# Will this change to a Trainium2 kernel pass its check?

The kernel runs 3 model parts in a row (sdxl, openelm, qwen317) on the 8 cores of one Trainium2 chip. It is written with Tile and Bass and kept as a source tree under src/, which a build step joins into one file. The check builds it, runs it in the instruction-level simulator with the race detector on, and compares the outputs with a reference. The source before the change passes.

## The change

~~~diff
--- a/src/common/linear.py
+++ b/src/common/linear.py
@@ -1,5 +1,6 @@
 def chain(nc, out, pairs, first=True):
     pairs = list(pairs)
     for n, (lhsT, rhs) in enumerate(pairs):
-        nc.tensor.matmul(out, lhsT, rhs, start=first and n == 0, stop=n == len(pairs) - 1)
+        made = nc.tensor.matmul(out, lhsT, rhs, start=first and n == 0, stop=n == len(pairs) - 1)
+    return made
 
--- a/src/common/mlp.py
+++ b/src/common/mlp.py
@@ -23,7 +23,4 @@
         chain(k.nc, ps[:], ((lhs(mt), rhs(c, mt)) for mt in range(mts)))
         k.copy(engines[c % len(engines)], out, ps[:])
         yield
-def run(work):
-    for _ in work:
-        pass
 
--- /dev/null
+++ b/src/common/pipeline.py
@@ -0,0 +1,44 @@
+from src.common.core import ALU, P
+from src.common.linear import chain
+class Sems:
+    def __init__(self, k):
+        self.pe, self.act, self.dve = (k.tc.alloc_semaphore(f"pipeline_{n}") for n in ("pe", "act", "dve"))
+def hidden(k, banks, hid, tokens, kts, rhs, weight, mts, act, acts, bias=None):
+    nc, sems, n_mt, depth = k.nc, k.sems, len(mts), len(k.arena.banks[banks])
+    ps = [k.bank(banks, [P, tokens]) for _ in range(depth)]
+    done = {(sems.pe, 2 * n_mt): [], (sems.act, n_mt): [*acts[:n_mt]], (sems.dve, n_mt): [hid, *ps]}
+    with k.tc.tile_critical(name="mlp_hidden", done=done):
+        for i in range(2 * n_mt):
+            which, mt = divmod(i, n_mt)
+            bank, cols = ps[i % depth], slice(mts[mt], mts[mt] + P)
+            if i >= depth:
+                last = i - depth
+                nc.tensor.wait_ge(*((sems.act, last + 1) if last < n_mt else (sems.dve, last - n_mt + 1)))
+            chain(nc, bank[:], ((weight(which, n, cols), rhs(n)) for n in range(kts))).then_inc(sems.pe, 1)
+            engine = (nc.scalar, nc.vector)[which]
+            engine.wait_ge(sems.pe, i + 1)
+            if which == 0:
+                kw = {} if bias is None else {"bias": bias[0][:, mt : mt + 1]}
+                nc.scalar.activation(acts[mt][:], bank[:], act, **kw).then_inc(sems.act, 1)
+                continue
+            nc.vector.wait_ge(sems.act, mt + 1)
+            if bias is None:
+                made = nc.vector.tensor_mul(hid[:, mt, :], bank[:], acts[mt][:])
+            else:
+                made = nc.vector.scalar_tensor_tensor(out=hid[:, mt, :], in0=bank[:], scalar=bias[1][:, mt : mt + 1], in1=acts[mt][:], op0=ALU.add, op1=ALU.mult)
+            made.then_inc(sems.dve, 1)
+def down(k, banks, part, outs, lhs, rhs, mts, cols):
+    nc, sems, depth = k.nc, k.sems, len(k.arena.banks[banks])
+    ps = [k.bank(banks, [P, cols]) for _ in range(depth)]
+    half = len(outs) // 2
+    done = {(sems.pe, len(outs)): [], (sems.act, len(outs) - half): [part, *ps[0::2]], (sems.dve, half): [part, *ps[1::2]]}
+    with k.tc.tile_critical(name="mlp_down", done=done):
+        for c, out in enumerate(outs):
+            bank = ps[c % depth]
+            if c >= depth:
+                nc.tensor.wait_ge((sems.act, sems.dve)[c % 2], (c - depth) // 2 + 1)
+            chain(nc, bank[:], ((lhs(mt), rhs(c, mt)) for mt in range(mts))).then_inc(sems.pe, 1)
+            (nc.scalar, nc.vector)[c % 2].wait_ge(sems.pe, c + 1)
+            copy = (nc.scalar.copy, nc.vector.tensor_copy)[c % 2]
+            copy(out, bank[:]).then_inc((sems.act, sems.dve)[c % 2], 1)
+
--- a/src/openelm/ffn.py
+++ b/src/openelm/ffn.py
@@ -1,15 +1,27 @@
-from src.common import mlp
+from src.common import mlp, pipeline
 from src.common.core import ACT, P
 from src.common.linear import chain
 from src.openelm import config as cfg
-def work(k, half, banks):
+def parts(k, half):
     hT, hid, part = k.tile("o_h2T_all"), k.tile(f"o_hid{half}"), k.tile(f"o_part{half}")
     rhs = lambda n: hT[:, :, 32 * n + 16 * half : 32 * n + 16 * half + 16]
     weight = lambda i, n, cols: k.tile(f"o_w{('gate', 'up')[i]}{n % 4 // 2}")[:, n % 2, n // 4, cols]
     down = lambda c, mt: k.tile(f"o_wdown{c // 2}")[:, mt, cfg.PIECE * (c % 2) : cfg.PIECE * (c % 2 + 1)]
     acts = [k.tile(f"o_act{n}") for n in range(4)]
-    yield from mlp.hidden(k, banks, hid, P, cfg.KT, rhs, weight, cfg.MTS, ACT.Silu, acts)
-    yield from mlp.down(k, banks, [part[:, j, :] for j in range(4)], lambda mt: hid[:, mt, :], down, 4, cfg.PIECE)
+    first = (hid, P, cfg.KT, rhs, weight, cfg.MTS, ACT.Silu, acts)
+    return first, ([part[:, j, :] for j in range(4)], lambda mt: hid[:, mt, :], down, 4, cfg.PIECE)
+def critical(k, half, banks):
+    first, second = parts(k, half)
+    pipeline.hidden(k, banks, *first)
+    pipeline.down(k, banks, k.tile(f"o_part{half}"), *second)
+    send_parts(k, half)
+def background(k, half, banks):
+    first, second = parts(k, half)
+    yield from mlp.hidden(k, banks, *first)
+    yield from mlp.down(k, banks, *second)
+    send_parts(k, half)
+def send_parts(k, half):
+    part = k.tile(f"o_part{half}")
     k.exchange.scatter(f"o_part_all{half}", part[:], "R (S q) j c -> S (j q) R c", dst=k.tile(f"o_part_all{half}")[0:64, :, :], hold="arrived" if half == 0 else None)
 def total(k, half, group):
     ps, got = k.bank(group, [P, cfg.PIECE]), k.tile(f"o_part_all{half}")
--- a/src/qwen317/ffn.py
+++ b/src/qwen317/ffn.py
@@ -1,4 +1,4 @@
-from src.common import mlp
+from src.common import pipeline
 from src.common.core import ACT, P
 from src.common.linear import chain
 from src.qwen317 import config as cfg
@@ -9,13 +9,10 @@
     hT, hid, part = k.tile("q_hT_all"), k.tile("q_hid"), k.tile("q_part")
     rhs = lambda n: hT[:, :, 16 * n : 16 * n + 16]
     acts = [k.tile(f"q_act{n}") for n in range(6)]
-    work = mlp.hidden(k, "mm", hid, P, cfg.KT, rhs, lambda i, n, cols: weight(k, i, n, cols), cfg.MTS, ACT.Silu, acts)
     meanwhile()
-    mlp.run(work)
-    ps = [k.bank("mm", [P, 512]) for _ in range(4)]
-    for c in range(4):
-        chain(k.nc, ps[c][:], ((hid[:, mt, :], k.tile(f"q_wdown{c // 2}")[:, mt, c % 2 * 512 : c % 2 * 512 + 512]) for mt in range(6)))
-        k.copy("av"[c % 2], part[:, c, :], ps[c][:])
+    pipeline.hidden(k, "mm", hid, P, cfg.KT, rhs, lambda i, n, cols: weight(k, i, n, cols), cfg.MTS, ACT.Silu, acts)
+    down = lambda c, mt: k.tile(f"q_wdown{c // 2}")[:, mt, c % 2 * 512 : c % 2 * 512 + 512]
+    pipeline.down(k, "mm", part, [part[:, c, :] for c in range(4)], lambda mt: hid[:, mt, :], down, len(cfg.MTS), 512)
     src = part[:].rearrange("p c n -> p (c n)").rearrange("p (j n) -> p j n", n=cfg.PIECE)
     k.exchange.scatter("q_part_all", src, "R (S q) j c -> S (j q) R c")
 def finish(k):
--- a/src/schedule.py
+++ b/src/schedule.py
@@ -2,8 +2,8 @@
 from src.common.arena import Arena
 from src.common.core import Core
 from src.common.exchange import Exchange
-from src.common.mlp import run
 from src.common.order import Filler, warm
+from src.common.pipeline import Sems
 from src.common.stages import AT
 from src.common.stream import Stream
 from src.openelm import attn as o_attn
@@ -80,9 +80,7 @@
     k.arena.set_banks(tr=(0, 1), mm=(4, 5, 2, 3), wide=(6,), stat=(7,), warm=(7,))
     y1 = ffn.begin(k, 1, "wide")
     warm(k, 12)
-    run(ffn.hidden(k, 1, "mm"))
-    run(ffn.down(k, 1, "mm"))
-    ffn.send_parts(k, 1)
+    ffn.critical(k, 1, "mm")
     resume(k, "s_red1")
     k.arena.set_banks(tr=(0, 1), mm=(2, 3, 6), bg=(4, 5), wide=(6, 3), acc=(7,), stat=(7,), warm=(7,))
     k.filler.add(ffn.background(k, 0, "bg"))
@@ -111,10 +109,10 @@
     k.exchange.open(["o_part_all0", "o_part_all1", "q_hT_all", "s_part_all0", "s_y_all1"], held=2)
     ffn.send_out(k, 1)
     k.exchange.zero(LAST)
-    run(o_ffn.work(k, 0, "mm"))
+    o_ffn.critical(k, 0, "mm")
     ffn.send_parts(k, 0)
     k.stream.gate(k.exchange.sent)
-    k.filler.add(o_ffn.work(k, 1, "bg"))
+    k.filler.add(o_ffn.background(k, 1, "bg"))
     k.filler.take(8)
     at(k, "o_red0")
     o_ffn.total(k, 0, "wide")
@@ -144,7 +142,7 @@
         k.arena = Arena(sbuf, psum, REGIONS + o_plan.REGIONS + q_plan.REGIONS)
         loads = {**load.weights(k), **o_load.weights(k), **q_load.weights(k)}
         k.stream = Stream(k, [(name, loads[name]) for name in LOADS])
-        k.exchange, k.filler = Exchange(k), Filler()
+        k.exchange, k.filler, k.sems = Exchange(k), Filler(), Sems(k)
         sdxl(k)
         openelm(k)
         qwen(k)
--- a/src/sdxl/ffn.py
+++ b/src/sdxl/ffn.py
@@ -1,4 +1,4 @@
-from src.common import mlp
+from src.common import mlp, pipeline
 from src.common.core import ACT, BF16, P
 from src.common.linear import chain
 from src.common.norms import layer_norm_pair
@@ -22,18 +22,22 @@
         k.nc.vector.tensor_mul(view(tmp[:]), turn[:, :, :, par, :], view(gain))
         k.nc.vector.tensor_add(own[:], tmp[:], bias)
         k.exchange.gather(f"s_h3T_all{par}", own[:].rearrange("p k n -> p (k n)"), "R p c -> S p R c", hold="arrived" if par == 1 else None)
-def hidden(k, par, banks):
+def hidden(k, par):
     hT, hid, bias = k.tile(f"s_h3T_all{par}"), k.tile(f"s_hid{par}"), (column(k, "sdxl_b_gate"), column(k, "sdxl_b_up"))
     rhs = lambda n: hT[:, :, n * 32 : (n + 1) * 32].rearrange("p r (h q) -> p h r q", h=2)
     weight = lambda i, n, cols: k.tile(f"s_w{('gate', 'up')[i]}{n % 2}")[:, n // 2, cols]
     acts = [k.tile(f"s_act{n}") for n in range(5)]
-    yield from mlp.hidden(k, banks, hid, 256, cfg.KT, rhs, weight, range(0, cfg.HID, P), ACT.Gelu_apprx_tanh, acts, bias)
-def down(k, par, banks):
+    return hid, 256, cfg.KT, rhs, weight, range(0, cfg.HID, P), ACT.Gelu_apprx_tanh, acts, bias
+def down(k, par, half):
     hid, part = k.tile(f"s_hid{par}"), k.tile(f"s_part{par}")
+    lhs = lambda mt: hid[:, mt, half * P : (half + 1) * P]
+    rhs = lambda c, mt: k.tile(f"s_wdown{c // 2}")[:, mt, c % 2 * 320 : c % 2 * 320 + 320]
+    return [part[:, j, half, :] for j in range(4)], lhs, rhs, cfg.HT, cfg.QUARTER
+def critical(k, par, banks):
+    pipeline.hidden(k, banks, *hidden(k, par))
     for half in range(2):
-        lhs = lambda mt: hid[:, mt, half * P : (half + 1) * P]
-        rhs = lambda c, mt: k.tile(f"s_wdown{c // 2}")[:, mt, c % 2 * 320 : c % 2 * 320 + 320]
-        yield from mlp.down(k, banks, [part[:, j, half, :] for j in range(4)], lhs, rhs, cfg.HT, cfg.QUARTER)
+        pipeline.down(k, banks, k.tile(f"s_part{par}"), *down(k, par, half))
+    send_parts(k, par)
 def send_parts(k, par):
     part = k.tile(f"s_part{par}")
     k.exchange.scatter(f"s_part_all{par}", part[:].rearrange("p j h c -> p (j h) c"), "R (S q) a c -> S (a q) R c", hold="arrived" if par == 1 else None)
@@ -58,6 +62,7 @@
             at = 32 * j4 + 16 * half
             k.nc.sync.dma_start(out=rows[par, half, :, :, j4 * 320 : (j4 + 1) * 320], in_=every[at : at + 16, :, :])
 def background(k, par, banks):
-    yield from hidden(k, par, banks)
-    yield from down(k, par, banks)
+    yield from mlp.hidden(k, banks, *hidden(k, par))
+    for half in range(2):
+        yield from mlp.down(k, banks, *down(k, par, half))
 
~~~

## Review

Nothing has been printed yet beyond the change itself, which moves the MLP hidden and down products, except those of the background work, into tile_critical blocks with hand-made semaphores. How does src/schedule.py set the banks and order around each changed stage?

~~~text
$ cat -n src/schedule.py | sed -n '72,151p'
72	    crossattn.queries(k)
73	    at(k, "s_cattn")
74	    crossattn.attend(k)
75	    at(k, "s_co")
76	    oproj.cross_out(k)
77	    at(k, "s_ln3")
78	    ffn.norm_and_gather(k)
79	    resume(k, "s_ffn1")
80	    k.arena.set_banks(tr=(0, 1), mm=(4, 5, 2, 3), wide=(6,), stat=(7,), warm=(7,))
81	    y1 = ffn.begin(k, 1, "wide")
82	    warm(k, 12)
83	    run(ffn.hidden(k, 1, "mm"))
84	    run(ffn.down(k, 1, "mm"))
85	    ffn.send_parts(k, 1)
86	    resume(k, "s_red1")
87	    k.arena.set_banks(tr=(0, 1), mm=(2, 3, 6), bg=(4, 5), wide=(6, 3), acc=(7,), stat=(7,), warm=(7,))
88	    k.filler.add(ffn.background(k, 0, "bg"))
89	    k.filler.take(4)
90	    warm(k, 8)
91	    ffn.reduce(k, 1, y1)
92	def openelm(k):
93	    k.exchange.open(["o_kvT_all", "o_h2T_all"], held=2)
94	    k.arena.now = AT["o_in"]
95	    o_load.pad(k)
96	    k.stream.pump()
97	    k.nc.gpsimd.memset(k.tile("o_V")[:, :, :, 64:65], 1.0)
98	    o_inputs.run(k)
99	    at(k, "o_qkv")
100	    o_qkv.run(k)
101	    at(k, "o_kv")
102	    o_qkv.share_kv(k)
103	    resume(k, "o_attn")
104	    k.exchange.zero(["s_y_all1"])
105	    o_attn.attend(k)
106	    at(k, "o_wo")
107	    o_attn.project(k)
108	    k.filler.drain()
109	    warm(k, 14)
110	    resume(k, "o_ffn0")
111	    k.exchange.open(["o_part_all0", "o_part_all1", "q_hT_all", "s_part_all0", "s_y_all1"], held=2)
112	    ffn.send_out(k, 1)
113	    k.exchange.zero(LAST)
114	    run(o_ffn.work(k, 0, "mm"))
115	    ffn.send_parts(k, 0)
116	    k.stream.gate(k.exchange.sent)
117	    k.filler.add(o_ffn.work(k, 1, "bg"))
118	    k.filler.take(8)
119	    at(k, "o_red0")
120	    o_ffn.total(k, 0, "wide")
121	    at(k, "q_in")
122	    q_inputs.run(k)
123	    q_inputs.residual(k)
124	    ffn.reduce(k, 0, ffn.begin(k, 0, "wide"))
125	    k.filler.drain()
126	    k.exchange.open(["q_part_all", *LAST], held=0)
127	def qwen(k):
128	    resume(k, "q_ffn")
129	    k.arena.set_banks(tr=(0, 1), mm=(2, 3, 6, 7), bg=(4, 5), wide=(0, 1), warm=(4,))
130	    q_ffn.run(k, lambda: (ffn.send_out(k, 0), k.exchange.to_first("o_y_all0", k.tile("o_y0")[:])))
131	    o_ffn.total(k, 1, "bg")
132	    warm(k, 18)
133	    k.exchange.to_first("o_y_all1", k.tile("o_y1")[:])
134	    for par in (1, 0):
135	        ffn.store(k, par)
136	    o_ffn.store(k, 0)
137	    at(k, "q_out")
138	    q_ffn.finish(k)
139	    q_ffn.store(k)
140	    o_ffn.store(k, 1)
141	def run_all(tc, ins, outs):
142	    k = Core(tc, ins, outs)
143	    with tc.sbuf_pool(name="arena", bufs=1) as sbuf, tc.psum_pool(name="banks", bufs=1) as psum, tc.manual_schedule():
144	        k.arena = Arena(sbuf, psum, REGIONS + o_plan.REGIONS + q_plan.REGIONS)
145	        loads = {**load.weights(k), **o_load.weights(k), **q_load.weights(k)}
146	        k.stream = Stream(k, [(name, loads[name]) for name in LOADS])
147	        k.exchange, k.filler = Exchange(k), Filler()
148	        sdxl(k)
149	        openelm(k)
150	        qwen(k)
151	        k.exchange.close()
~~~

The schedule showed mm=(2, 3, 6) at src/schedule.py line 87, so depth may be 3 where pipeline.down indexes its wait by c % 2. How does the arena hand out PSUM banks and SBUF tiles, and what does k.bank make?

~~~text
$ cat -n src/common/arena.py | sed -n '1,56p'
1	from concourse import mybir
2	from src.common.stages import ORDER
3	SBUF_BYTES = 191 * 1024
4	BANKS = 8
5	BANK_BYTES = 2048
6	SIZES = {mybir.dt.float32: 4, mybir.dt.bfloat16: 2}
7	class Region:
8	    def __init__(self, name, shape, dtype, first, last, load=None):
9	        self.name, self.shape, self.dtype, self.first, self.last, self.offset = name, shape, dtype, first, last, None
10	        self.load = first if load is None else load
11	        size = SIZES[dtype]
12	        for n in shape[1:]:
13	            size *= n
14	        self.bytes = -(-size // 32) * 32
15	    def meets(self, other):
16	        return self.first <= other.last and other.first <= self.last
17	WEIGHTS = [(1, 1), (1, 0.5), (0.5, 0.5), (2, 1), (1, 2), (0, 1), (1, 0), (0.25, 0.5), (0.5, 1)]
18	def pack(regions, capacity=SBUF_BYTES):
19	    for n, (a, b) in enumerate(WEIGHTS):
20	        try:
21	            return place(sorted(regions, key=lambda r: -(r.bytes**a) * (r.last - r.first + 1) ** b), capacity)
22	        except MemoryError as e:
23	            if n == len(WEIGHTS) - 1:
24	                raise e
25	def place(regions, capacity):
26	    placed = []
27	    for r in regions:
28	        busy = sorted((o.offset, o.offset + o.bytes) for o in placed if o.meets(r))
29	        at = 0
30	        for lo, hi in busy:
31	            if at + r.bytes <= lo:
32	                break
33	            at = max(at, hi)
34	        if at + r.bytes > capacity:
35	            raise MemoryError(f"no room for {r.name} ({r.bytes} bytes, stages {r.first} to {r.last}) at {at}")
36	        r.offset = at
37	        placed.append(r)
38	    return {r.name: r for r in regions}
39	class Arena:
40	    def __init__(self, sbuf, psum, regions):
41	        self.sbuf, self.psum, self.regions, self.now, self.serial = sbuf, psum, pack(regions), 0, 0
42	        self.banks, self.turn = {}, {}
43	    def check(self, name):
44	        r = self.regions[name]
45	        assert r.first <= self.now <= r.last, f"{name} is planned for {ORDER[r.first]} to {ORDER[r.last]}, not {ORDER[self.now]}"
46	    def tile(self, name):
47	        r = self.regions[name]
48	        return self.sbuf.tile(list(r.shape), r.dtype, name=name, offset=r.offset)
49	    def set_banks(self, **groups):
50	        self.banks, self.turn = groups, dict.fromkeys(groups, 0)
51	    def bank(self, group, shape, dtype=mybir.dt.float32):
52	        choice = self.banks[group]
53	        first = choice[self.turn[group] % len(choice)]
54	        self.turn[group] += 1
55	        self.serial += 1
56	        return self.psum.tile(list(shape), dtype, name=f"{group}_{self.serial}", offset=first * BANK_BYTES)
~~~

arena.bank places a new tile at the bank's offset. Open hazards: a bank overwrite with the wrong semaphore, weights not in done, and semaphores reused across blocks. The change relies on the done argument of tile_critical, whose meaning nothing printed so far has shown. Which pages of docs describe tile_critical and its semaphores?

~~~text
$ grep -rnE 'tile_critical|critical' docs
(library or docs, not printed)
~~~

The grep of docs pointed to docs/trainium-docs/programming-models/02-tile.md lines 118 to 155 on critical sections. What must done list, and does the section reset or base its semaphores?

~~~text
$ cat -n docs/trainium-docs/programming-models/02-tile.md | sed -n '114,178p'
(library or docs, not printed)
~~~

By the page, with done, the listed values count from the section's entry, an omitted tensor that the context writes keeps the drains, and the order of the body's instructions among themselves is left to the kernel. The change alters src/common/mlp.py. How did the old generator choose engines, acts tiles and banks, and what order did it trace?

~~~text
$ cat -n src/common/mlp.py | sed -n '1,28p'
1	from src.common.core import ALU, P
2	from src.common.linear import chain
3	def hidden(k, banks, hid, tokens, kts, rhs, weight, mts, act, acts, bias=None):
4	    nc = k.nc
5	    for mt, at in enumerate(mts):
6	        gate, kw = k.bank(banks, [P, tokens]), {}
7	        chain(nc, gate[:], ((weight(0, n, slice(at, at + P)), rhs(n)) for n in range(kts)))
8	        if bias is not None:
9	            kw["bias"] = bias[0][:, mt : mt + 1]
10	        nc.scalar.activation(acts[mt][:], gate[:], act, **kw)
11	        yield
12	    for mt, at in enumerate(mts):
13	        up = k.bank(banks, [P, tokens])
14	        chain(nc, up[:], ((weight(1, n, slice(at, at + P)), rhs(n)) for n in range(kts)))
15	        if bias is None:
16	            nc.vector.tensor_mul(hid[:, mt, :], up[:], acts[mt][:])
17	        else:
18	            nc.vector.scalar_tensor_tensor(out=hid[:, mt, :], in0=up[:], scalar=bias[1][:, mt : mt + 1], in1=acts[mt][:], op0=ALU.add, op1=ALU.mult)
19	        yield
20	def down(k, banks, outs, lhs, rhs, mts, cols, engines="av"):
21	    for c, out in enumerate(outs):
22	        ps = k.bank(banks, [P, cols])
23	        chain(k.nc, ps[:], ((lhs(mt), rhs(c, mt)) for mt in range(mts)))
24	        k.copy(engines[c % len(engines)], out, ps[:])
25	        yield
26	def run(work):
27	    for _ in work:
28	        pass
~~~

mlp.py left bank order to Tile. In-body order is now the kernel's own, so chunk 3 of pipeline.down at depth 3 is a hazard: ps[0] is reused while the wait names dve, yet chunk 0 is copied under act. How does the simulator's race detector judge two accesses: by happens-before order or by observed time?

~~~text
$ grep -rnE 'race detector|race_detect|happens.before|vector clock' docs
(library or docs, not printed)
~~~

The schedule lines read so far are 72 to 151, with set_banks at lines 80, 87 and 129. The change splits the OpenELM work into critical and background parts. Which outs, tiles and column width does src/openelm/ffn.py give to the down product?

~~~text
$ cat -n src/openelm/ffn.py | sed -n '1,22p'
1	from src.common import mlp
2	from src.common.core import ACT, P
3	from src.common.linear import chain
4	from src.openelm import config as cfg
5	def work(k, half, banks):
6	    hT, hid, part = k.tile("o_h2T_all"), k.tile(f"o_hid{half}"), k.tile(f"o_part{half}")
7	    rhs = lambda n: hT[:, :, 32 * n + 16 * half : 32 * n + 16 * half + 16]
8	    weight = lambda i, n, cols: k.tile(f"o_w{('gate', 'up')[i]}{n % 4 // 2}")[:, n % 2, n // 4, cols]
9	    down = lambda c, mt: k.tile(f"o_wdown{c // 2}")[:, mt, cfg.PIECE * (c % 2) : cfg.PIECE * (c % 2 + 1)]
10	    acts = [k.tile(f"o_act{n}") for n in range(4)]
11	    yield from mlp.hidden(k, banks, hid, P, cfg.KT, rhs, weight, cfg.MTS, ACT.Silu, acts)
12	    yield from mlp.down(k, banks, [part[:, j, :] for j in range(4)], lambda mt: hid[:, mt, :], down, 4, cfg.PIECE)
13	    k.exchange.scatter(f"o_part_all{half}", part[:], "R (S q) j c -> S (j q) R c", dst=k.tile(f"o_part_all{half}")[0:64, :, :], hold="arrived" if half == 0 else None)
14	def total(k, half, group):
15	    ps, got = k.bank(group, [P, cfg.PIECE]), k.tile(f"o_part_all{half}")
16	    chain(k.nc, ps[:], ((k.tile("o_halves")[0:64, half, :], got[0:64, r, :]) for r in range(8)))
17	    k.nc.vector.tensor_add(k.tile(f"o_y{half}")[:], ps[:], k.tile("o_x1")[:])
18	def store(k, half):
19	    every, rows = k.tile(f"o_y_all{half}"), k.outs[1].rearrange("(h s q) n -> h q s n", h=2, s=8)
20	    for j in range(4):
21	        at = 32 * j + 16 * half
22	        k.nc.sync.dma_start(out=rows[half, :, :, j * cfg.PIECE : (j + 1) * cfg.PIECE], in_=every[at : at + 16, :, :])
~~~

src/openelm/ffn.py line 12 gives four outs part[:, j, :], and no set_banks stands between line 87 and line 129, so mm is (2, 3, 6) at line 114. The docs grep pointed to docs/trainium-docs/memories/02-psum.md lines 189 and 206 on unordered accesses to one PSUM bank. What does the rule there say of a matmul against another engine's read?

~~~text
$ cat -n docs/trainium-docs/memories/02-psum.md | sed -n '184,212p'
(library or docs, not printed)
~~~

02-psum.md says unordered accesses of two engines to one quadrant of one bank raise a conflict, and the Tile page says an in-body order belongs to the kernel. Which lines of lib speak of the done argument or of PsumBankConflict?

~~~text
$ grep -rnE 'done=|PsumBankConflict' lib/concourse
(library or docs, not printed)
~~~

The lib grep pointed to race_detector.pyi line 44. Which order does the detector take as proof, and which races does it list?

~~~text
$ cat -n lib/concourse/race_detector.pyi | sed -n '1,75p'
(library or docs, not printed)
~~~

The detector file gives PsumBankConflict for, among other cases, a pair of accesses by different engines that share a bank and a 32-partition quadrant and have no order between them; the kept drains rest on the docs page. What does the check say of the unordered reuse of bank ps[0]?

## Verdict

1. The change puts the hidden and down products, except those of the background work, into tile_critical bodies with done. Before, these products stood outside such sections, each took a fresh tile (mlp.py lines 6, 13, 22; Qwen's down in its own ffn.py) and Tile ordered bank reuse. The order of a body's instructions among themselves is now the kernel's.
2. Hidden: PE waits for the reader of chunk i - depth, act for gate and dve for up; the wait matches at depths 3 and 4. Closed.
3. Counts: hidden adds 2 * n_mt, n_mt and n_mt; down adds 4, 2 and 2. They equal the listed values, and Tile counts from entry. Closed.
4. SDXL and Qwen down: four outs on four banks (schedule.py lines 80, 129), so the in-body bank wait is never reached. Closed.
5. OpenELM half 0: schedule.py line 87 sets mm=(2, 3, 6), and no set_banks follows before line 129. Depth is 3 with four outs (openelm/ffn.py line 12). Chunk 3 rewrites ps[0], which ACT copies as chunk 0. The wait picks its semaphore by c % 2 = 1, hence dve >= 1, which is chunk 1's copy. It needed act >= 1. Nothing orders ACT's read before PE's write. This weighs most and should fire: unordered accesses of two engines to one quadrant of one bank are a PsumBankConflict, a data race.
6. done also lists ps[0] under act although DVE copies it last; kept drains likely cover that.
7. Open: hT, the weights and hid in mlp_down are left out of done; by the docs page Tile keeps the drains where the context writes an omitted tensor. A block from these drains was not excluded by the lines read.

Forecast: data race.

## The check

~~~text
tile_stack_sdxl_openelm_qwen317.py: 37 modules, 1463 lines
E   concourse.bass_interp.WorkerRaceCondition: Worker process crashed during simulation: 1 (exit code 1), 2 (exit code 1), 3 (exit code 1), 4 (exit code 1), 5 (exit code 1), 6 (exit code 1), 7 (exit code 1), 8 (exit code 1)
E   Worker 1 raised bass_rust.PsumBankConflict: PSUM bank conflict (core 0): PE WRITE(mm_150_2430) and the earlier Activation READ(mm_150_2430) both use PSUM bank 2, partitions 0-31, and nothing orders them: the earlier instruction is Activation instruction #89 and engine PE is only synchronized with Activation instructions through #88. Two engines may not access one 2048-byte PSUM bank within the same 32-partition quadrant at the same time, reads included and whether or not their bytes overlap (here partitions 0-127 on Activation and 0-127 on PE): the bank is one single-ported RAM per partition and the hardware does not arbitrate. On trn2 the NEFF runs to completion and NRT reports TRAINIUM_NC_ERROR_TYPE_PSUM_COLLISION (NRT_EXEC_COMPLETED_WITH_ERR, code 1004), a colliding read can return corrupted data and a colliding Activation or DVE write is mostly dropped; measured for every pairing of a PE write, an Activation read or write and a DVE read or write in one block, clean across quadrants and across banks. Order the two with a semaphore wait, or put them on different banks. (neuron-
E   Prior Instruction I-2440 : ACT TensorCopy wait:S[pipeline_act]>=13 out=[dt.bfloat16@o_part0_2296_set:[[1536, 128], [1, 384]]] in=[dt.float32@mm_150_2430_set:[[384, 128], [1, 384]]]  update:S[pipeline_act]++1 layer=timed_kernel
E   Current Instruction I-2454 :  PE Matmult wait:S[pipeline_dve]>=14 out=[dt.float32@mm_150_2430_set:[[384, 128], [1, 384]]] in=[dt.bfloat16@o_wdown1_1659_set+384:[[3072, 128], [1, 384]], dt.bfloat16@o_hid0_2295_set:[[512, 128], [1, 128]]] start_tensor_calc=True stop_tensor_calc=False tile_size=(128, 128) tile_position=(0, 0)  layer=timed_kernel
E   Prior READ AP: PhysicalAccessPattern(ap=[[384, 128], [1, 384]], offset=0, dtype=dt.float32, dynamic_ap_info=None, memref='mm_150_2430', memsetref='mm_150_2430_set', shape_register=None, bass_ap=None)
E   Current WRITE AP: PhysicalAccessPattern(ap=[[384, 128], [1, 384]], offset=0, dtype=dt.float32, dynamic_ap_info=None, memref='mm_150_2430', memsetref='mm_150_2430_set', shape_register=None, bass_ap=None)
E   Prior Instruction Traceback:
E     File "test_sim_stack_sdxl_openelm_qwen317.py", line 1161, in test_tile_stack_sdxl_openelm_qwen317
E       _rtest()
E     File "test_sim_stack_sdxl_openelm_qwen317.py", line 867, in test_tile_stack_sdxl_openelm_qwen317
E       _ret = tile_stack_sdxl_openelm_qwen317_kernel(tc, ins, outs)
E     File "src/main.py:8, in tile_stack_sdxl_openelm_qwen317_kernel
E       schedule__run_all(tc, ins, outs)
E     File "src/schedule.py:147, in schedule__run_all
E       schedule__openelm(k)
E     File "src/schedule.py:112, in schedule__openelm
E       openelm_ffn__critical(k, 0, "mm")
E     File "src/openelm/ffn.py:16, in openelm_ffn__critical
E       common_pipeline__down(k, banks, k.tile(f"o_part{half}"), *second)
E     File "src/common/pipeline.py:43, in common_pipeline__down
E       copy(out, bank[:]).then_inc((sems.act, sems.dve)[c % 2], 1)
E   Current Instruction Traceback:
E     File "test_sim_stack_sdxl_openelm_qwen317.py", line 1161, in test_tile_stack_sdxl_openelm_qwen317
E       _rtest()
E     File "test_sim_stack_sdxl_openelm_qwen317.py", line 867, in test_tile_stack_sdxl_openelm_qwen317
E       _ret = tile_stack_sdxl_openelm_qwen317_kernel(tc, ins, outs)
E     File "src/main.py:8, in tile_stack_sdxl_openelm_qwen317_kernel
E       schedule__run_all(tc, ins, outs)
E     File "src/schedule.py:147, in schedule__run_all
E       schedule__openelm(k)
E     File "src/schedule.py:112, in schedule__openelm
E       openelm_ffn__critical(k, 0, "mm")
E     File "src/openelm/ffn.py:16, in openelm_ffn__critical
E       common_pipeline__down(k, banks, k.tile(f"o_part{half}"), *second)
E     File "src/common/pipeline.py:40, in common_pipeline__down
E       common_linear__chain(nc, bank[:], ((lhs(mt), rhs(c, mt)) for mt in range(mts))).then_inc(sems.pe, 1)
E     File "src/common/linear.py:4, in common_linear__chain
E       made = nc.tensor.matmul(out, lhsT, rhs, start=first and n == 0, stop=n == len(pairs) - 1)
E   (The other workers' errors are in this exception's `raised`, and on stderr.)
1 failed
~~~

## Finding the cause

The check answered that PE's write to bank 2 and ACT's read are unordered: the PE instruction waited for pipeline_dve at 14 and not for pipeline_act at 14, the value after ACT's copy. Open still are the tiles left out of done. Does check.log hold a warning on kept drains or on a tile outside done, or another conflict on other workers?

~~~text
$ grep -rnE '[Ww]arn|drain|done=|nothing orders them' check.log
3:WARNING: tile_critical section (traced at src/common/pipeline.py:10) still waits and drains, because done= leaves out s_h3T_all1_978, s_wgate0_886, s_wgate1_895, vectors_556, s_wup0_904, s_wup1_913
4:WARNING: tile_critical section (traced at src/common/pipeline.py:35) still waits and drains, because done= leaves out s_wdown0_983, s_hid1_1327, s_wdown1_1264
5:WARNING: tile_critical section (traced at src/common/pipeline.py:35) still waits and drains, because done= leaves out s_wdown0_983, s_hid1_1327, s_wdown1_1264
6:WARNING: tile_critical section (traced at src/common/pipeline.py:10) still waits and drains, because done= leaves out o_h2T_all_1654, o_wgate0_1561, o_wgate1_1567, o_wup0_1573, o_wup1_1579
7:WARNING: tile_critical section (traced at src/common/pipeline.py:35) still waits and drains, because done= leaves out o_wdown0_1657, o_hid0_2295, o_wdown1_1659
8:WARNING: tile_critical section (traced at src/common/pipeline.py:10) still waits and drains, because done= leaves out q_hT_all_2138, q_wgate0_1917, q_wgate1_1924, q_wgate2_2103, q_wgate3_2110, q_wgate4_2117, q_wgate5_2124, q_wup0_2129, q_wup1_2593, q_wup2_2600, q_wup3_2687, q_wup4_2694, q_wup5_2701
9:WARNING: tile_critical section (traced at src/common/pipeline.py:35) still waits and drains, because done= leaves out q_wdown0_2706, q_hid_2726, q_wdown1_2716
503:E   Worker 1 raised bass_rust.PsumBankConflict: PSUM bank conflict (core 0): PE WRITE(mm_150_2430) and the earlier Activation READ(mm_150_2430) both use PSUM bank 2, partitions 0-31, and nothing orders them: the earlier instruction is Activation instruction #89 and engine PE is only synchronized with Activation ins
549:WARNING  concourse:_compat.py:1116 tile_critical section (traced at src/common/pipeline.py:10) still waits and drains, because done= leaves out s_h3T_all1_978, s_wgate0_886, s_wgate1_895, vectors_556, s_wup0_904, s_wup1_913
550:WARNING  concourse:_compat.py:1116 tile_critical section (traced at src/common/pipeline.py:35) still waits and drains, because done= leaves out s_wdown0_983, s_hid1_1327, s_wdown1_1264
551:WARNING  concourse:_compat.py:1116 tile_critical section (traced at src/common/pipeline.py:35) still waits and drains, because done= leaves out s_wdown0_983, s_hid1_1327, s_wdown1_1264
552:WARNING  concourse:_compat.py:1116 tile_critical section (traced at src/common/pipeline.py:10) still waits and drains, because done= leaves out o_h2T_all_1654, o_wgate0_1561, o_wgate1_1567, o_wup0_1573, o_wup1_1579
553:WARNING  concourse:_compat.py:1116 tile_critical section (traced at src/common/pipeline.py:35) still waits and drains, because done= leaves out o_wdown0_1657, o_hid0_2295, o_wdown1_1659
554:WARNING  concourse:_compat.py:1116 tile_critical section (traced at src/common/pipeline.py:10) still waits and drains, because done= leaves out q_hT_all_2138, q_wgate0_1917, q_wgate1_1924, q_wgate2_2103, q_wgate3_2110, q_wgate4_2117, q_wgate5_2124, q_wup0_2129, q_wup1_2593, q_wup2_2600, q_wup3_2687, q_wup4_2694, q_
[cut]
~~~

The check's traceback names src/common/pipeline.py lines 40 and 43 in the section mlp_down. How do the lines of the down section in the file stand, so that the wait and the done dictionary can be matched to chunk c and bank c % depth?

~~~text
$ cat -n src/common/pipeline.py | sed -n '1,44p'
1	from src.common.core import ALU, P
2	from src.common.linear import chain
3	class Sems:
4	    def __init__(self, k):
5	        self.pe, self.act, self.dve = (k.tc.alloc_semaphore(f"pipeline_{n}") for n in ("pe", "act", "dve"))
6	def hidden(k, banks, hid, tokens, kts, rhs, weight, mts, act, acts, bias=None):
7	    nc, sems, n_mt, depth = k.nc, k.sems, len(mts), len(k.arena.banks[banks])
8	    ps = [k.bank(banks, [P, tokens]) for _ in range(depth)]
9	    done = {(sems.pe, 2 * n_mt): [], (sems.act, n_mt): [*acts[:n_mt]], (sems.dve, n_mt): [hid, *ps]}
10	    with k.tc.tile_critical(name="mlp_hidden", done=done):
11	        for i in range(2 * n_mt):
12	            which, mt = divmod(i, n_mt)
13	            bank, cols = ps[i % depth], slice(mts[mt], mts[mt] + P)
14	            if i >= depth:
15	                last = i - depth
16	                nc.tensor.wait_ge(*((sems.act, last + 1) if last < n_mt else (sems.dve, last - n_mt + 1)))
17	            chain(nc, bank[:], ((weight(which, n, cols), rhs(n)) for n in range(kts))).then_inc(sems.pe, 1)
18	            engine = (nc.scalar, nc.vector)[which]
19	            engine.wait_ge(sems.pe, i + 1)
20	            if which == 0:
21	                kw = {} if bias is None else {"bias": bias[0][:, mt : mt + 1]}
22	                nc.scalar.activation(acts[mt][:], bank[:], act, **kw).then_inc(sems.act, 1)
23	                continue
24	            nc.vector.wait_ge(sems.act, mt + 1)
25	            if bias is None:
26	                made = nc.vector.tensor_mul(hid[:, mt, :], bank[:], acts[mt][:])
27	            else:
28	                made = nc.vector.scalar_tensor_tensor(out=hid[:, mt, :], in0=bank[:], scalar=bias[1][:, mt : mt + 1], in1=acts[mt][:], op0=ALU.add, op1=ALU.mult)
29	            made.then_inc(sems.dve, 1)
30	def down(k, banks, part, outs, lhs, rhs, mts, cols):
31	    nc, sems, depth = k.nc, k.sems, len(k.arena.banks[banks])
32	    ps = [k.bank(banks, [P, cols]) for _ in range(depth)]
33	    half = len(outs) // 2
34	    done = {(sems.pe, len(outs)): [], (sems.act, len(outs) - half): [part, *ps[0::2]], (sems.dve, half): [part, *ps[1::2]]}
35	    with k.tc.tile_critical(name="mlp_down", done=done):
36	        for c, out in enumerate(outs):
37	            bank = ps[c % depth]
38	            if c >= depth:
39	                nc.tensor.wait_ge((sems.act, sems.dve)[c % 2], (c - depth) // 2 + 1)
40	            chain(nc, bank[:], ((lhs(mt), rhs(c, mt)) for mt in range(mts))).then_inc(sems.pe, 1)
41	            (nc.scalar, nc.vector)[c % 2].wait_ge(sems.pe, c + 1)
42	            copy = (nc.scalar.copy, nc.vector.tensor_copy)[c % 2]
43	            copy(out, bank[:]).then_inc((sems.act, sems.dve)[c % 2], 1)
~~~

check.log answered that seven warnings report kept drains for left-out tiles and repeats worker 1's conflict on mm_150; src/common/pipeline.py lines 34 and 39 both assume that bank parity follows chunk parity. With the semaphore chosen by the earlier chunk, does the check pass?

The message names PE's write to tile mm_150 in bank 2 and the earlier ACT copy out of it, with nothing ordering them. Banks mm=(2, 3, 6) give pipeline.down a depth of 3 for four outs. Chunk 3 takes ps[0], the bank of chunk 0, whose reader is ACT. Line 39 of src/common/pipeline.py, added by the change, picks the semaphore by c % 2 = 1, so PE waits for pipeline_dve at 13 + 1 = 14, the copy of chunk 1. The reader is chunk c - depth = 0, hence pipeline_act. At an even depth both choices agree, and with four outs the depth-4 down sections do not reach the wait. Line 34 makes the same parity assumption: it lists ps[0] under act alone, although DVE copies chunk 3 out of it.

~~~diff
--- a/src/common/pipeline.py
+++ b/src/common/pipeline.py
@@ -31,12 +31,12 @@
     nc, sems, depth = k.nc, k.sems, len(k.arena.banks[banks])
     ps = [k.bank(banks, [P, cols]) for _ in range(depth)]
     half = len(outs) // 2
-    done = {(sems.pe, len(outs)): [], (sems.act, len(outs) - half): [part, *ps[0::2]], (sems.dve, half): [part, *ps[1::2]]}
+    done = {(sems.pe, len(outs)): [], (sems.act, len(outs) - half): [part, *ps], (sems.dve, half): [part, *ps]}
     with k.tc.tile_critical(name="mlp_down", done=done):
         for c, out in enumerate(outs):
             bank = ps[c % depth]
             if c >= depth:
-                nc.tensor.wait_ge((sems.act, sems.dve)[c % 2], (c - depth) // 2 + 1)
+                nc.tensor.wait_ge((sems.act, sems.dve)[(c - depth) % 2], (c - depth) // 2 + 1)
             chain(nc, bank[:], ((lhs(mt), rhs(c, mt)) for mt in range(mts))).then_inc(sems.pe, 1)
             (nc.scalar, nc.vector)[c % 2].wait_ge(sems.pe, c + 1)
             copy = (nc.scalar.copy, nc.vector.tensor_copy)[c % 2]
~~~

The check likely passes: chunk 3 waits for pipeline_act one above its count at entry, which is the copy of chunk 0, and each bank is finished only when both engines are. The warnings on kept drains remain, since done still leaves out the same tiles.

~~~text
tile_stack_sdxl_openelm_qwen317.py: 37 modules, 1463 lines
Relative error of output 0 in the simulator: 5.029e-03
Relative error of output 1 in the simulator: 6.229e-03
Relative error of output 2 in the simulator: 7.345e-03
1 passed
~~~

The fix was run again with one part left out at a time (lines of the changed kernel):
- src/common/pipeline.py:34: not needed, the check passes without it.
- src/common/pipeline.py:39: needed, the last part left.

What is left of the fix, which passes:

~~~diff
--- a/src/common/pipeline.py
+++ b/src/common/pipeline.py
@@ -36,7 +36,7 @@
         for c, out in enumerate(outs):
             bank = ps[c % depth]
             if c >= depth:
-                nc.tensor.wait_ge((sems.act, sems.dve)[c % 2], (c - depth) // 2 + 1)
+                nc.tensor.wait_ge((sems.act, sems.dve)[(c - depth) % 2], (c - depth) // 2 + 1)
             chain(nc, bank[:], ((lhs(mt), rhs(c, mt)) for mt in range(mts))).then_inc(sems.pe, 1)
             (nc.scalar, nc.vector)[c % 2].wait_ge(sems.pe, c + 1)
             copy = (nc.scalar.copy, nc.vector.tensor_copy)[c % 2]
~~~

## Why

In mlp_down of src/common/pipeline.py, OpenELM's half 0 has four outs and three banks, mm=(2, 3, 6), so chunk 3 rewrites ps[0], the bank of chunk 0. ACT copies chunk 0 out and increments pipeline_act, but line 39 chose its semaphore by c % 2, so PE waited for pipeline_dve at 14, the copy of chunk 1. The check raised PsumBankConflict on mm_150 in bank 2, PE's write against ACT's earlier read. Choosing by (c - depth) % 2 on line 39 passed, also without the edit of line 34.

In these runs, reuse of a bank inside the mlp_down section failed where PE's wait counted another engine's copy and held where it counted the copy by the bank's previous reader; the source before the change had no such section and passed.

Read before the verdict: src/schedule.py:72-151, src/common/arena.py:1-56, docs/trainium-docs/programming-models/02-tile.md:114-178, src/common/mlp.py:1-28, src/openelm/ffn.py:1-22, docs/trainium-docs/memories/02-psum.md:184-212, lib/concourse/race_detector.pyi:1-75.
